# Will this change to a Trainium2 kernel pass its check?

The kernel runs 3 model parts in a row (loftr, wavlm, wan) on the 8 cores of one Trainium2 chip. It is written with Tile and Bass and kept as a source tree under src/, which a build step joins into one file. The check builds it, runs it in the instruction-level simulator with the race detector on, and compares the outputs with a reference. The source before the change passes.

## The change

~~~diff
--- a/src/common/warm.py
+++ b/src/common/warm.py
@@ -1,6 +1,6 @@
 def warm(h, k, bank, count, operand="ident"):
     rhs = k[operand][:, :].unsqueeze(1).to_broadcast([128, 4, 128])
-    for _ in range(min(count, 1)):
+    for _ in range(count):
         ins = h.nc.tensor.matmul(bank[:, :], lhsT=k[operand][:, :], rhs=rhs, start=True, stop=True)
     return h.pe.up(ins)
 def filler(h, k, bank):
--- a/src/schedule.py
+++ b/src/schedule.py
@@ -19,19 +19,26 @@
     return t[:, :, :, :].rearrange(pattern)
 def flat3(t):
     return t[:, :, :].rearrange("p a b -> p (a b)")
-def run(tc, ins, outs):
-    nc = tc.nc
-    arena = Arena(nc)
-    h = Hands(tc)
-    s = Stream(tc)
-    x = Exchange(tc)
-    s.small, s.rows, s.late, s.bias = (Lane(tc, None, n) for n in ("small", "rows", "late", "bias"))
-    k = arena.plan(consts.ROWS)
-    l, w, n = arena.plan(loftr_plan.ROWS), arena.plan(wavlm_plan.ROWS), arena.plan(wan_plan.ROWS)
-    ins = {name: v[:] for name, v in ins.items()}
-    ins["table"] = nc.inline_tensor(consts.table_data(), name="table_in")[:, :]
-    ins["percore"] = nc.inline_tensor(consts.per_core_data().reshape(8 * 128, consts.PER_CORE), name="percore_in")[:, :]
-    y0, y1 = Rows(nc, "y0_all", NA + NB, BF16), Rows(nc, "y1_all", NA, BF16)
+class Program:
+    def __init__(self, tc, ins, outs):
+        nc = tc.nc
+        self.tc, self.outs = tc, outs
+        self.h, self.s, self.x = Hands(tc), Stream(tc), Exchange(tc)
+        arena = Arena(nc)
+        self.k = arena.plan(consts.ROWS)
+        self.l, self.w, self.n = arena.plan(loftr_plan.ROWS), arena.plan(wavlm_plan.ROWS), arena.plan(wan_plan.ROWS)
+        for name in ("small", "rows", "late", "bias"):
+            setattr(self.s, name, Lane(tc, None, name))
+        self.ins = {name: v[:] for name, v in ins.items()}
+        self.ins["table"] = nc.inline_tensor(consts.table_data(), name="table_in")[:, :]
+        per_core = consts.per_core_data().reshape(8 * 128, consts.PER_CORE)
+        self.ins["percore"] = nc.inline_tensor(per_core, name="percore_in")[:, :]
+        self.y0, self.y1 = Rows(nc, "y0_all", NA + NB, BF16), Rows(nc, "y1_all", NA, BF16)
+    def parts(self):
+        return self.h, self.s, self.x, self.k, self.l, self.w, self.n, self.ins
+def loftr_layer(p):
+    h, s, x, k, l, w, n, ins = p.parts()
+    nc = h.nc
     loftr.opening(h, s, k, l, ins)
     with s.block(h, "stream_loftr", small=[s.late]):
         wan_loads.mem_rows(s, n, ins)
@@ -55,6 +62,9 @@
         wan_loads.vector_rows(h, s.late, nc.sync, k["rows2"], ins)
     loftr.closing(h, k, l, n)
     loftr.feed_forward(h, k, l)
+def wavlm_layer(p):
+    h, s, x, k, l, w, n, ins = p.parts()
+    nc = h.nc
     wavlm.project(h, s, k, w, l["l_y"], l["l_y"][:, :, 0:NA])
     window(x, w)
     loftr.rows_out(h, k, l)
@@ -84,6 +94,8 @@
     with s.block(h, "stream_cq3", gate=w["w_parts1"]):
         wan_loads.square(s, n, ins, "cq", range(3, 4))
     wavlm.finish(h, k, w)
+def wan_self_attention(p):
+    h, s, x, k, l, w, n, ins = p.parts()
     wan.input_norm(h, k, n, w)
     x.gather((flat(n["n_ng"]), flat3(n["n_wn"])))
     wan.modulation(h, k, n, 1)
@@ -100,9 +112,13 @@
         wan_loads.square(s, n, ins, "o", range(1, 4))
     wan.self_attention(h, k, n)
     x.scatter((flat(n["n_recv"]), flat(n["n_send"])))
-    x.gather((n["n_kv2g"][:, :, :, :, :].rearrange("p r t a c -> p r (t a c)"), flat3(n["n_kvs2"][:, :, :, :].rearrange("p t a c -> p t (a c)"))),
-             stream="quiet")
+    source = n["n_kvs2"][:, :, :, :].rearrange("p t a c -> p (t a c)")
+    x.gather((n["n_kv2g"][:, :, :, :, :].rearrange("p r t a c -> p r (t a c)"), source), stream="quiet")
     x.settle("quiet")
+def wan_tokens(p):
+    h, s, x, k, l, w, n, ins = p.parts()
+    nc = h.nc
+    y0, y1 = p.y0, p.y1
     wan.keep_warm(h, k, 14)
     wan.spread_rest(h, n)
     wan.zeros(h, n)
@@ -114,6 +130,10 @@
         wan_loads.feed_forward(s, n, ins)
         for rows in (y0, y1):
             rows.clear(s.bias, nc.sync, n["n_zero"])
+def wan_end(p):
+    h, s, x, k, l, w, n, ins = p.parts()
+    nc = h.nc
+    tc, outs, y0, y1 = p.tc, p.outs, p.y0, p.y1
     x.gather(*((flat(n[f"n_hg{c}"]), flat3(n[f"n_h3{c}"])) for c in range(4)))
     x.after(n["n_hg3"][:, :, :, :])
     y0.send(x, l["l_ynat"])
@@ -135,4 +155,11 @@
     for b, y in enumerate(yall):
         dst = outs[2][:, b * 768 : b * 768 + 768].rearrange("(r p) f -> p r f", p=NA)
         (nc.sync, nc.scalar)[b].dma_start(out=dst, in_=y[:, :, :])
+def run(tc, ins, outs):
+    p = Program(tc, ins, outs)
+    loftr_layer(p)
+    wavlm_layer(p)
+    wan_self_attention(p)
+    wan_tokens(p)
+    wan_end(p)
 
~~~

## Review

The diff alters the loop in warm of src/common/warm.py, which now runs count times in place of at most once, and splits run in src/schedule.py into functions. Which lines of src/ call warm, keep_warm or filler, with what bank and what count?

~~~text
$ grep -rnE 'warm\(|filler\(|import.*warm|\.warm' src
src/wan/norm.py:3:from src.common.warm import filler
src/wan/norm.py:15:        out=t["n_n"][:, :, :], kt=KT, n=N, eps=EPS, fill=filler(h, k, h.bank[Wan.SPARE_NORM]), gaps=(5, 8),
src/wan/cross.py:4:from src.common.warm import filler
src/wan/cross.py:24:        fill=filler(h, k, h.bank[Wan.SPARE_CROSS]),
src/wan/output.py:4:from src.common.warm import filler
src/wan/output.py:35:    filler(h, k, h.bank[Wan.SPARE_OUTPUT])(3)
src/wan/layer.py:4:from src.common.warm import warm
src/wan/layer.py:19:def keep_warm(h, k, count, bank=7):
src/wan/layer.py:21:        warm(h, k, h.bank[bank], count)
src/wan/selfatt.py:5:from src.common.warm import filler
src/wan/selfatt.py:30:    fill = filler(h, k, h.bank[Wan.SPARE])
src/wavlm/close.py:4:from src.common.warm import filler
src/wavlm/close.py:12:        out=t["w_c"][:, :, :], kt=KT, n=N, eps=EPS, fill=filler(h, k, h.bank[Wavlm.SPARE_NORM]),
src/wavlm/attend.py:4:from src.common.warm import filler
src/wavlm/attend.py:15:        fill=filler(h, k, h.bank[Wavlm.SPARE]),
src/schedule.py:61:    wan.keep_warm(h, k, 16)
src/schedule.py:76:    wan.keep_warm(h, k, 10)
src/schedule.py:83:    wan.keep_warm(h, k, 8)
src/schedule.py:91:    wan.keep_warm(h, k, 10)
src/schedule.py:98:    wan.keep_warm(h, k, 6, bank=5)
src/schedule.py:106:    wan.keep_warm(h, k, 14)
src/schedule.py:126:    wan.keep_warm(h, k, 12)
src/common/warm.py:1:def warm(h, k, bank, count, operand="ident"):
src/common/warm.py:6:def filler(h, k, bank):
src/common/warm.py:9:            warm(h, k, bank, count)
src/loftr/layer.py:3:from src.common.warm import filler, warm
src/loftr/layer.py:20:        warm(h, k, h.bank[Loftr.SPARE], 7, "ones")
src/loftr/layer.py:46:        warm(h, k, h.bank[Loftr.SPARE], 4)
src/loftr/layer.py:66:        mixed = attend.mix(h, k, t, filler(h, k, h.bank[Loftr.SPARE_LATE]))
src/loftr/layer.py:78:        warm(h, k, h.bank[Loftr.SPARE_LATE], 2)
src/loftr/close.py:4:from src.common.warm import filler
src/loftr/close.py:21:        out=t["l_n"][:, :, :], kt=KT, n=N, eps=EPS, fill=filler(h, k, h.bank[Loftr.SPARE]), gaps=(3, 0),
src/loftr/project.py:4:from src.common.warm import filler
src/loftr/project.py:24:        out=t["l_n"][:, :, :], kt=KT, n=N, eps=EPS, fill=filler(h, k, h.bank[Loftr.SPARE]), gaps=(4, 8),
~~~

The grep listed the calls, among them seven keep_warm calls in src/schedule.py, direct warm calls in src/loftr/layer.py, and filler calls on banks named SPARE in the three layers. What does filler do with a count of zero, which in warm leaves ins unset both before and after?

~~~text
$ cat -n src/common/warm.py | sed -n '1,20p'
1	def warm(h, k, bank, count, operand="ident"):
2	    rhs = k[operand][:, :].unsqueeze(1).to_broadcast([128, 4, 128])
3	    for _ in range(min(count, 1)):
4	        ins = h.nc.tensor.matmul(bank[:, :], lhsT=k[operand][:, :], rhs=rhs, start=True, stop=True)
5	    return h.pe.up(ins)
6	def filler(h, k, bank):
7	    def fill(count):
8	        if count:
9	            warm(h, k, bank, count)
10	    return fill
~~~

Line 8 of src/common/warm.py skips a zero count, and line 5 raises h.pe once, on the last matmul; those lines did not show the semaphore. Hands(tc) and Lane are built in the diff, so how does src/common/lanes.py, likely the home of both, count an up?

~~~text
$ cat -n src/common/lanes.py | sed -n '1,70p'
1	from contextlib import contextmanager
2	LN_EXP, GELU = "natural_log_exp_and_others", "gelu_apprx_tanh_and_others"
3	class Lane:
4	    def __init__(self, tc, engine, name):
5	        self.e, self.sem, self.n, self.held = engine, tc.alloc_semaphore(name), 0, []
6	    def up(self, ins, by=1):
7	        ins.then_inc(self.sem, by)
8	        self.n += by
9	        return self.n
10	    def then(self, ins):
11	        self.wait(self, self.up(ins))
12	        return self.n
13	    def wait(self, lane, count):
14	        if count:
15	            self.e.wait_ge(lane.sem, count)
16	    def holds(self, *tensors, at=None):
17	        self.held.append((at, [t[:] for t in tensors]))
18	class Hands:
19	    def __init__(self, tc):
20	        self.tc, self.nc = tc, tc.nc
21	        nc = tc.nc
22	        self.pe, self.act, self.dve, self.pool = (
23	            Lane(tc, e, n) for e, n in ((nc.tensor, "pe"), (nc.scalar, "act"), (nc.vector, "dve"), (nc.gpsimd, "pool"))
24	        )
25	        self.sp = Lane(tc, nc.sync, "sp")
26	        self.lanes = [self.pe, self.act, self.dve, self.pool, self.sp]
27	        self._me = {}
28	        self.bank = [nc.alloc_psum_tensor(f"bank{i}", [128, 512]) for i in range(8)]
29	    def me(self, engine):
30	        key = str(engine.engine)
31	        if key not in self._me:
32	            self._me[key] = engine.partition_id()
33	        return self._me[key]
34	    def table(self, name):
35	        self.nc.scalar.preload_act_table_set(name)
36	    @contextmanager
37	    def section(self, name, extra=()):
38	        done = {}
39	        lanes = [*self.lanes, *extra]
40	        for lane in lanes:
41	            lane.n, lane.held = 0, []
42	        with self.tc.tile_critical(name=name, done=done):
43	            yield
44	            for lane in lanes:
45	                assert lane.n or not lane.held, f"{name}: {lane.sem} holds tensors but never counts"
46	                if lane.n:
47	                    done[(lane.sem, lane.n)] = []
48	                for at, tensors in lane.held:
49	                    done.setdefault((lane.sem, at or lane.n), []).extend(tensors)
~~~

Lines 6 to 9 of src/common/lanes.py raise the semaphore and n together, once per warm whatever the count, and lines 40 and 41 restart n in each section. Program now builds Arena after Hands, Stream and Exchange. Does Arena in src/common/arena.py place memory at construction or in plan, so that the new order moves an offset?

~~~text
$ cat -n src/common/arena.py | sed -n '1,60p'
1	from concourse import mybir
2	BF16, F32 = mybir.dt.bfloat16, mybir.dt.float32
3	SIZES = dict(W1=73728, W2=46080, WM=27648, WF=9216, CK=16384, AC=38912)
4	def region_starts():
5	    at, out = 0, {}
6	    for name, size in SIZES.items():
7	        out[name] = at
8	        at += size
9	    return out, at
10	STARTS, TOTAL = region_starts()
11	class Arena:
12	    def __init__(self, nc):
13	        self.nc = nc
14	        self.base = -(-nc.sbuf_base // 32) * 32
15	        self.fence = nc.alloc_sbuf_tensor("arena", [128, TOTAL], mybir.dt.uint8, align_bytes=32)
16	        self.placed = {}
17	    def place(self, name, shape, dtype, region, offset=0):
18	        size = mybir.dt.size(dtype)
19	        for n in shape[1:]:
20	            size *= n
21	        assert offset % 32 == 0 and offset + size <= SIZES[region], (name, offset, size, region)
22	        t = self.nc.alloc_sbuf_tensor_at(name, list(shape), dtype, offset=self.base + STARTS[region] + offset)
23	        self.placed[name] = t
24	        return t
25	    def plan(self, rows):
26	        return {name: self.place(name, shape, dtype, region, offset) for name, shape, dtype, region, offset in rows}
~~~

Line 14 of src/common/arena.py takes base from nc.sbuf_base at construction, and line 22 places each tile at base plus a region start and an offset, so SBUF taken by Stream or Exchange in its constructor could now move that base. Which lines of src/ define those classes or allocate memory or semaphores?

~~~text
$ grep -rnE 'class |alloc_|dram_tensor|SPARE|sbuf_base' src
src/wan/norm.py:15:        out=t["n_n"][:, :, :], kt=KT, n=N, eps=EPS, fill=filler(h, k, h.bank[Wan.SPARE_NORM]), gaps=(5, 8),
src/wan/cross.py:24:        fill=filler(h, k, h.bank[Wan.SPARE_CROSS]),
src/wan/output.py:35:    filler(h, k, h.bank[Wan.SPARE_OUTPUT])(3)
src/wan/selfatt.py:30:    fill = filler(h, k, h.bank[Wan.SPARE])
src/wavlm/close.py:12:        out=t["w_c"][:, :, :], kt=KT, n=N, eps=EPS, fill=filler(h, k, h.bank[Wavlm.SPARE_NORM]),
src/wavlm/attend.py:15:        fill=filler(h, k, h.bank[Wavlm.SPARE]),
src/common/arena.py:11:class Arena:
src/common/arena.py:14:        self.base = -(-nc.sbuf_base // 32) * 32
src/common/arena.py:15:        self.fence = nc.alloc_sbuf_tensor("arena", [128, TOTAL], mybir.dt.uint8, align_bytes=32)
src/common/arena.py:22:        t = self.nc.alloc_sbuf_tensor_at(name, list(shape), dtype, offset=self.base + STARTS[region] + offset)
src/common/banks.py:1:class Loftr:
src/common/banks.py:14:    SPARE = 3
src/common/banks.py:15:    SPARE_LATE = 1
src/common/banks.py:16:class Wavlm:
src/common/banks.py:19:    VECTORS, SPARE = 7, 7
src/common/banks.py:20:    OUTPUT, SUM, SQUARES, SPARE_NORM = 2, 6, 7, 2
src/common/banks.py:22:class Wan:
src/common/banks.py:31:    MIX_A, MIX_B, SPARE = 0, 1, 0
src/common/banks.py:32:    OUTPUT, SPARE_OUTPUT = (2, 3), 5
src/common/banks.py:35:    CROSS_SCORES, CROSS_TURNED, CROSS_MIX, SPARE_CROSS = (0, 1, 2), (3, 4), (0, 1), 7
src/common/banks.py:36:    SPARE_NORM = 5
src/common/stream.py:4:class Stream:
src/common/lanes.py:3:class Lane:
src/common/lanes.py:5:        self.e, self.sem, self.n, self.held = engine, tc.alloc_semaphore(name), 0, []
src/common/lanes.py:18:class Hands:
src/common/lanes.py:28:        self.bank = [nc.alloc_psum_tensor(f"bank{i}", [128, 512]) for i in range(8)]
src/common/root.py:1:class Rows:
src/common/root.py:4:        self.all = nc.dram_tensor(name, [8, rows, 768], dtype)
src/common/exchange.py:7:class Exchange:
src/loftr/layer.py:20:        warm(h, k, h.bank[Loftr.SPARE], 7, "ones")
src/loftr/layer.py:46:        warm(h, k, h.bank[Loftr.SPARE], 4)
src/loftr/layer.py:66:        mixed = attend.mix(h, k, t, filler(h, k, h.bank[Loftr.SPARE_LATE]))
src/loftr/layer.py:78:        warm(h, k, h.bank[Loftr.SPARE_LATE], 2)
src/loftr/close.py:21:        out=t["l_n"][:, :, :], kt=KT, n=N, eps=EPS, fill=filler(h, k, h.bank[Loftr.SPARE]), gaps=(3, 0),
src/loftr/project.py:24:        out=t["l_n"][:, :, :], kt=KT, n=N, eps=EPS, fill=filler(h, k, h.bank[Loftr.SPARE]), gaps=(4, 8),
src/build.py:43:class Module:
src/build.py:112:            self.edit(n.lineno, line.index(n.name.encode(), line.index(b"class " if isinstance(n, ast.ClassDef) else b"def ", n.col_offset) + 4), n.name, self.prefix + n.name)
~~~

The list shows alloc_sbuf_ calls in src/ at lines 15 and 22 of src/common/arena.py and nowhere else. In src/common/banks.py Wan.SPARE and MIX_A are both bank 0. Hazard: a repeated warm may write bank 0 under a live MIX_A. How does src/wan/selfatt.py order them?

~~~text
$ cat -n src/wan/selfatt.py | sed -n '1,68p'
1	import math
2	from concourse import bass, mybir
3	from src.common.banks import Wan
4	from src.common import consts, norms, softmax
5	from src.common.warm import filler
6	from src.wan.config import D, EPS, SCALE, VA, VB
7	ALU, ACT = mybir.AluOpType, mybir.ActivationFunctionType
8	BF16 = mybir.dt.bfloat16
9	def scales(h, k, t):
10	    nc, pe, act, dve = h.nc, h.pe, h.act, h.dve
11	    half = h.me(nc.tensor) % 2
12	    sg = t["n_sg"]
13	    done = pe.up(nc.tensor.matmul(h.bank[Wan.KEY_SCALE][:, :], lhsT=k["ones"][0:8, :], rhs=sg[0:8, 0:512], start=True, stop=True))
14	    for u in range(6):
15	        lhsT = sg[0:8, 512 + u * 128 : 640 + u * 128] if u < 4 else sg[0:8, bass.ds(half * 256 + (512 + (u - 4) * 128), 128)]
16	        ins = nc.tensor.matmul(h.bank[Wan.QUERY_SCALE][:, u : u + 1], lhsT=lhsT, rhs=k["ones"][0:8, 0:1], start=True, stop=True)
17	    cols = pe.up(ins)
18	    act.wait(pe, done)
19	    for part in range(2):
20	        keys = slice(part * 256, part * 256 + 256)
21	        dve.wait(act, norms.rsqrt(h, t["n_rk"][:, keys], h.bank[Wan.KEY_SCALE][:, keys], 1.0 / D, EPS))
22	        for i in range(2):
23	            x = t["n_rot"][:, i * 512 + part * 256 : i * 512 + part * 256 + 256]
24	            ins = nc.vector.tensor_tensor(x, x, t["n_rk"][:, keys], ALU.mult)
25	    act.wait(pe, cols)
26	    rq = norms.rsqrt(h, t["n_rq"][:, :], h.bank[Wan.QUERY_SCALE][:, 0:6], 1.0 / D, EPS, factor=math.log(SCALE))
27	    return dve.up(ins), rq
28	def attention(h, k, t, keys, rq):
29	    nc, pe, act, dve = h.nc, h.pe, h.act, h.dve
30	    fill = filler(h, k, h.bank[Wan.SPARE])
31	    rot, p, neg, tot = t["n_rot"], t["n_p"], t["n_neg"], t["n_tot"]
32	    pe.wait(dve, keys)
33	    scored, exps, turned, moved = [], [], {}, {}
34	    for u in range(6):
35	        q = 1024 + u * 128
36	        kcol = 0 if u < 4 else 512
37	        scored.append(pe.up(nc.tensor.matmul(h.bank[Wan.SCORES[u]][:, :], lhsT=rot[:, q : q + 128], rhs=rot[:, kcol : kcol + 512], start=True, stop=True)))
38	    dve.wait(act, rq)
39	    def maximum(u):
40	        dve.wait(pe, scored[u])
41	        dve.then(nc.vector.tensor_reduce(neg[:, u : u + 1], h.bank[Wan.SCORES[u]][:, :], mybir.AxisListType.X, ALU.max, negate=True))
42	        top = dve.up(nc.vector.tensor_tensor(neg[:, u : u + 1], neg[:, u : u + 1], t["n_rq"][:, u : u + 1], ALU.mult))
43	        act.wait(dve, top)
44	        if u >= 3:
45	            act.wait(pe, turned[u - 3])
46	        exps.append(softmax.row_exp(h, h.bank[Wan.SCORES[u]][:, :], p[:, u % 3, :], neg[:, u : u + 1], tot[:, u : u + 1], scale=t["n_rq"][:, u : u + 1]))
47	    def divided(u):
48	        dve.wait(act, exps[u])
49	        dve.then(nc.vector.reciprocal(tot[:, u : u + 1], tot[:, u : u + 1]))
50	        ready.append(dve.up(nc.vector.tensor_scalar(p[:, u % 3, :], p[:, u % 3, :], tot[:, u : u + 1], None, ALU.mult)))
51	    def turn(u):
52	        pe.wait(dve, ready[u])
53	        if u >= 2:
54	            pe.wait(act, moved[u - 2])
55	        view = h.bank[Wan.PROBS_TURNED[u % 2]][:, 0:256].bitcast(BF16)
56	        for rt in range(4):
57	            ins = nc.tensor.transpose(view[:, rt * 128 : rt * 128 + 128], p[:, u % 3, rt * 128 : rt * 128 + 128], k["ident"][:, :])
58	        turned[u] = pe.up(ins)
59	        if u < 4:
60	            fill(2)
61	    def move(u):
62	        act.wait(pe, turned[u])
63	        view = h.bank[Wan.PROBS_TURNED[u % 2]][:, 0:256].bitcast(BF16)
64	        moved[u] = act.up(nc.scalar.copy(t["n_pT"][:, :, u * 128 : u * 128 + 128], view.rearrange("p (r t) -> p r t", r=4)))
65	    ready = []
66	    maximum(0)
67	    maximum(1)
68	    divided(0)
~~~

Lines 51 to 60 of src/wan/selfatt.py put fill(2) behind the transposes of turns 0 to 3, with bank 0 written once there before and twice now; they did not show when MIX_A begins. The diff gives wan_self_attention no nc and splits local names. Does any line of run in src/schedule.py use a name that its new function lacks?

~~~text
$ cat -n src/schedule.py | sed -n '59,138p'
59	    window(x, w)
60	    loftr.rows_out(h, k, l)
61	    wan.keep_warm(h, k, 16)
62	    with s.block(h, "stream_raw", gate=w["w_vn"], small=[s.late]):
63	        wavlm_loads.loads(s, w, ins, ("o",))
64	        wan_loads.mod_columns(h, s, n, ins, 0)
65	        wavlm_loads.ffn_loads(s, w, ins)
66	        wan_loads.slot_columns(h, s, n, ins)
67	        wan_loads.late_small(h, s.late, nc.sync, n, ins)
68	    wavlm.attention(h, k, w)
69	    wavlm.vector_table(h, k, w)
70	    wan.modulation(h, k, n, 0)
71	    x.gather((n["n_modg0"][:, :].rearrange("p (r c) -> p r c", r=8), n["n_msend0"][:, :]))
72	    wavlm.close_attention(h, k, w, l["l_y"], l["l_y"][:, :, 0:NA])
73	    x.gather(*((flat(w[f"w_xg{c}"]), flat3(w[f"w_nb{c}"])) for c in range(2)))
74	    wan.spread(h, k, n)
75	    wan.fold(h, n, range(0, 3))
76	    wan.keep_warm(h, k, 10)
77	    with s.block(h, "stream_mod", gate=w["w_xg1"]):
78	        wan_loads.mod_columns(h, s, n, ins, 1)
79	    wavlm.feed_forward(h, k, w)
80	    x.scatter(*((flat(w[f"w_parts{c}"]), flat(w[f"w_part{c}"])) for c in range(2)))
81	    wan.rope_tables(h, k, n)
82	    wan.fold(h, n, range(3, 6))
83	    wan.keep_warm(h, k, 8)
84	    with s.block(h, "stream_cq3", gate=w["w_parts1"]):
85	        wan_loads.square(s, n, ins, "cq", range(3, 4))
86	    wavlm.finish(h, k, w)
87	    wan.input_norm(h, k, n, w)
88	    x.gather((flat(n["n_ng"]), flat3(n["n_wn"])))
89	    wan.modulation(h, k, n, 1)
90	    x.gather((n["n_modg1"][:, :].rearrange("p (r c) -> p r c", r=8), n["n_msend1"][:, :]))
91	    wan.keep_warm(h, k, 10)
92	    with s.block(h, "stream_cq1", gate=n["n_ng"]):
93	        wan_loads.square(s, n, ins, "cq", range(0, 3))
94	        wan_loads.square(s, n, ins, "o", range(0, 1))
95	    wan.queries_keys(h, k, n)
96	    x.gather((n["n_sg"][:, :], n["n_srow"][:, :]), pattern="R p f -> S (R p) f")
97	    wan.values_rope(h, k, n)
98	    wan.keep_warm(h, k, 6, bank=5)
99	    with s.block(h, "stream_co", gate=n["n_sg"]):
100	        wan_loads.square(s, n, ins, "o", range(1, 4))
101	    wan.self_attention(h, k, n)
102	    x.scatter((flat(n["n_recv"]), flat(n["n_send"])))
103	    x.gather((n["n_kv2g"][:, :, :, :, :].rearrange("p r t a c -> p r (t a c)"), flat3(n["n_kvs2"][:, :, :, :].rearrange("p t a c -> p t (a c)"))),
104	             stream="quiet")
105	    x.settle("quiet")
106	    wan.keep_warm(h, k, 14)
107	    wan.spread_rest(h, n)
108	    wan.zeros(h, n)
109	    wavlm.rows_out(h, k, w)
110	    with s.block(h, "stream_last", gate=n["n_recv"]):
111	        wan_loads.square(s, n, ins, "co", range(0, 4))
112	    wan.token_stages(h, k, n, w)
113	    with s.block(h, "stream_ffn", small=[s.bias]):
114	        wan_loads.feed_forward(s, n, ins)
115	        for rows in (y0, y1):
116	            rows.clear(s.bias, nc.sync, n["n_zero"])
117	    x.gather(*((flat(n[f"n_hg{c}"]), flat3(n[f"n_h3{c}"])) for c in range(4)))
118	    x.after(n["n_hg3"][:, :, :, :])
119	    y0.send(x, l["l_ynat"])
120	    y1.send(x, w["w_ynat"])
121	    gate = nc.sync.keepalive_nop([nc.sync.lower_ap(n["n_hg3"][:, :, :, :])])
122	    with tc.issue_after(gate.ins):
123	        y0.store(nc.sync, outs[0][0 : 8 * NA, :], 0, NA)
124	        y0.store(nc.sync, outs[0][8 * NA :, :], NA, NB)
125	        y1.store(nc.sync, outs[1][:, :])
126	    wan.keep_warm(h, k, 12)
127	    x.settle_all()
128	    wan.feed_forward(h, k, n)
129	    x.scatter(*((flat(n[f"n_parts{c}"]), flat(n[f"n_part{c}"])) for c in range(4)))
130	    wan.finish(h, k, n)
131	    yall = [n[f"n_yall{b}"] for b in range(2)]
132	    x.direct([y[:, :, :] for y in yall], lambda rank: [(y[:, rank, :], n[f"n_ynat{b}"][:, :]) for b, y in enumerate(yall)],
133	             lambda rank: [0], "root")
134	    x.settle_all()
135	    for b, y in enumerate(yall):
136	        dst = outs[2][:, b * 768 : b * 768 + 768].rearrange("(r p) f -> p r f", p=NA)
137	        (nc.sync, nc.scalar)[b].dma_start(out=dst, in_=y[:, :, :])
~~~

The printed lines 59 to 137 show no lost name: lines 87 to 105 use no nc, and 115 to 125 take nc from h, and y0, y1, tc and outs from p. Open: banks shared with a repeated warm, and SPARE is bank 0 beside MIX_A. Which scores, mixes and vectors share each SPARE bank in src/common/banks.py?

~~~text
$ cat -n src/common/banks.py | sed -n '1,36p'
1	class Loftr:
2	    TOKENS = 0
3	    SUM, SQUARES = 1, 2
4	    KEYS, VALUES, QUERIES = 3, (4, 5), 6
5	    KEYS_TURNED, VECTORS = 7, 7
6	    STATES = (0, 1, 2, 3)
7	    BEFORE = (0, 1)
8	    INSIDE, LATE_VECTORS = (4, 5), 6
9	    MIX, MIX_TURNED = (2, 3), 4
10	    OUTPUT = 5
11	    SOURCES = (3, 4)
12	    UP, DOWN = (6, 7), 0
13	    ROWS = 1
14	    SPARE = 3
15	    SPARE_LATE = 1
16	class Wavlm:
17	    KEYS, VALUES, QUERIES = 2, (3, 4), 5
18	    SCORES, TURNED, MIX = (0, 1, 2), (3, 4), (0, 1)
19	    VECTORS, SPARE = 7, 7
20	    OUTPUT, SUM, SQUARES, SPARE_NORM = 2, 6, 7, 2
21	    FOLD, ROWS = 2, 3
22	class Wan:
23	    MEM_TURNED = (0, 1, 2)
24	    MOD, SLOT_BIAS, TABLES = 6, 5, (4, 5)
25	    SUM, SQUARES = 6, 7
26	    PROJECTED = (0, 1, 2, 3)
27	    KEY_SQUARES, QUERY_SQUARES = 4, 5
28	    VALUES = (6, 7)
29	    KEY_SCALE, QUERY_SCALE = 6, 7
30	    SCORES, PROBS_TURNED = (0, 1, 2, 3, 4, 5), (6, 7)
31	    MIX_A, MIX_B, SPARE = 0, 1, 0
32	    OUTPUT, SPARE_OUTPUT = (2, 3), 5
33	    QUERIES, QUERY_SUM = (5, 6), 7
34	    KEYS_TURNED = (3, 4, 2)
35	    CROSS_SCORES, CROSS_TURNED, CROSS_MIX, SPARE_CROSS = (0, 1, 2), (3, 4), (0, 1), 7
36	    SPARE_NORM = 5
~~~

src/common/banks.py makes bank 0 SCORES[0], MIX_A and SPARE of Wan, and bank 7 VECTORS and SPARE of Wavlm. The first is safe to turn(0) by lines 48 and 52 of src/wan/selfatt.py. Which lines of selfatt.py open MIX_A, and does a fill come after it starts?

~~~text
$ cat -n src/wan/selfatt.py | sed -n '65,125p'
65	    ready = []
66	    maximum(0)
67	    maximum(1)
68	    divided(0)
69	    turn(0)
70	    maximum(2)
71	    divided(1)
72	    turn(1)
73	    move(0)
74	    maximum(3)
75	    divided(2)
76	    move(1)
77	    turn(2)
78	    maximum(4)
79	    divided(3)
80	    move(2)
81	    turn(3)
82	    maximum(5)
83	    divided(4)
84	    move(3)
85	    turn(4)
86	    divided(5)
87	    turn(5)
88	    pe.wait(act, moved[3])
89	    for rt in range(4):
90	        ins = nc.tensor.matmul(h.bank[Wan.MIX_A][:, :], lhsT=t["n_v"][:, rt, 0:128], rhs=t["n_pT"][:, rt, 0:512], start=rt == 0, stop=rt == 3)
91	    mixed = pe.up(ins)
92	    move(4)
93	    move(5)
94	    act.wait(pe, mixed)
95	    send = t["n_send"]
96	    act.up(nc.scalar.activation(
97	        send[:, :, 0, :], h.bank[Wan.MIX_A][:, :].rearrange("p (s t) -> p s t", s=8), ACT.Identity, bias=t["n_bslot"][:, VA : VA + 1]))
98	    pe.wait(act, moved[5])
99	    for rt in range(4):
100	        ins = nc.tensor.matmul(h.bank[Wan.MIX_B][:, 0:256], lhsT=t["n_v"][:, rt, 128:256], rhs=t["n_pT"][:, rt, 512:768], start=rt == 0, stop=rt == 3)
101	    dve.wait(pe, pe.up(ins))
102	    src = h.bank[Wan.MIX_B][:, 0:256].rearrange("p (s t) -> p s t", s=4)
103	    for i in range(2):
104	        mask = k["percore"][:, consts.HALF + i : consts.HALF + i + 1]
105	        ins = nc.vector.tensor_scalar(send[:, 4 * i : 4 * i + 4, 1, :], src, t["n_bslot"][:, VB : VB + 1], mask, ALU.add, ALU.mult)
106	    dve.up(ins)
~~~

Lines 81 to 91 of src/wan/selfatt.py put the last fill, in turn(3), ahead of MIX_A on tensor in the same list, so bank 0 is closed there. Other users pass fill= from src/wavlm/attend.py, src/wavlm/close.py, src/wan/cross.py, src/wan/norm.py, src/loftr/close.py and src/loftr/project.py; src/loftr/layer.py:66 hands a filler on by position, and src/wan/output.py:35 calls one at once. Where is each fill run, and with what count?

~~~text
$ grep -rnE 'fill\(|fill=|fill,|gaps|Wavlm\.VECTORS|bank\[7\]|SPARE|LATE_VECTORS' src
src/wan/norm.py:15:        out=t["n_n"][:, :, :], kt=KT, n=N, eps=EPS, fill=filler(h, k, h.bank[Wan.SPARE_NORM]), gaps=(5, 8),
src/wan/cross.py:24:        fill=filler(h, k, h.bank[Wan.SPARE_CROSS]),
src/wan/output.py:35:    filler(h, k, h.bank[Wan.SPARE_OUTPUT])(3)
src/wan/layer.py:53:        h.act.holds(w["w_c"], w["w_sq"], w["w_rs"], h.bank[7])
src/wan/selfatt.py:30:    fill = filler(h, k, h.bank[Wan.SPARE])
src/wan/selfatt.py:60:            fill(2)
src/wavlm/layer.py:17:        vectors.turn(h, k["vecs2"], k["rows2"], 0, ROWS_USED, k["ident"], h.bank[Wavlm.VECTORS])
src/wavlm/layer.py:18:        h.pe.holds(k["rows2"], k["ident"], h.bank[7])
src/wavlm/layer.py:19:        h.dve.holds(k["vecs2"], h.bank[7])
src/wavlm/layer.py:28:        h.pe.holds(*_names(t, "kg", "qbd", "pos", "p", "vn", "pT"), k["ident"], k["flip"], *h.bank[0:5], h.bank[7])
src/wavlm/close.py:12:        out=t["w_c"][:, :, :], kt=KT, n=N, eps=EPS, fill=filler(h, k, h.bank[Wavlm.SPARE_NORM]),
src/wavlm/attend.py:15:        fill=filler(h, k, h.bank[Wavlm.SPARE]),
src/common/warm.py:7:    def fill(count):
src/common/banks.py:8:    INSIDE, LATE_VECTORS = (4, 5), 6
src/common/banks.py:14:    SPARE = 3
src/common/banks.py:15:    SPARE_LATE = 1
src/common/banks.py:19:    VECTORS, SPARE = 7, 7
src/common/banks.py:20:    OUTPUT, SUM, SQUARES, SPARE_NORM = 2, 6, 7, 2
src/common/banks.py:31:    MIX_A, MIX_B, SPARE = 0, 1, 0
src/common/banks.py:32:    OUTPUT, SPARE_OUTPUT = (2, 3), 5
src/common/banks.py:35:    CROSS_SCORES, CROSS_TURNED, CROSS_MIX, SPARE_CROSS = (0, 1, 2), (3, 4), (0, 1), 7
src/common/banks.py:36:    SPARE_NORM = 5
src/common/attend.py:11:    fill(3)
src/common/attend.py:34:                fill(1)
src/common/norms.py:6:def center_and_scale(h, *, x, xb, ready, ones, banks, c, sq, rs, out, kt, n, eps, fill=lambda n: None, gaps=(3, 5)):
src/common/norms.py:14:    fill(gaps[0])
src/common/norms.py:23:    fill(gaps[1])
src/loftr/layer.py:20:        warm(h, k, h.bank[Loftr.SPARE], 7, "ones")
src/loftr/layer.py:36:        used = [*h.bank[0:6], h.bank[7]]
src/loftr/layer.py:46:        warm(h, k, h.bank[Loftr.SPARE], 4)
src/loftr/layer.py:53:        vectors.turn(h, k["vecs"], t["l_vrows"], 12, 36, k["ident"], h.bank[Loftr.LATE_VECTORS])
src/loftr/layer.py:66:        mixed = attend.mix(h, k, t, filler(h, k, h.bank[Loftr.SPARE_LATE]))
src/loftr/layer.py:78:        warm(h, k, h.bank[Loftr.SPARE_LATE], 2)
src/loftr/close.py:21:        out=t["l_n"][:, :, :], kt=KT, n=N, eps=EPS, fill=filler(h, k, h.bank[Loftr.SPARE]), gaps=(3, 0),
src/loftr/project.py:24:        out=t["l_n"][:, :, :], kt=KT, n=N, eps=EPS, fill=filler(h, k, h.bank[Loftr.SPARE]), gaps=(4, 8),
src/loftr/attend.py:51:    fill(3)
src/loftr/attend.py:57:    fill(1)
~~~

The list shows fills in src/common/attend.py at lines 11 and 34, in src/common/norms.py at 14 and 23, and in src/loftr/attend.py at 51 and 57. Hazard: fill(3) of attend.py now writes its spare bank three times, bank 7 for Wavlm. What stands around lines 11 and 34 on tensor, and does a wait on pe depend on the number?

~~~text
$ cat -n src/common/attend.py | sed -n '1,60p'
1	from concourse import mybir
2	from src.common import softmax
3	BF16 = mybir.dt.bfloat16
4	def weights(h, k, *, score, banks, p, pT, neg, total, turn_banks, fill):
5	    nc, pe, act, dve = h.nc, h.pe, h.act, h.dve
6	    scored = []
7	    for b, bank in enumerate(banks):
8	        for i in range(2):
9	            ins = score(2 * b + i, bank[:, i * 256 : (i + 1) * 256])
10	        scored.append(pe.up(ins))
11	    fill(3)
12	    done = {}
13	    exps = {}
14	    def maxima(b):
15	        dve.wait(pe, scored[b])
16	        top = softmax.row_max(h, banks[b][:, :].rearrange("p (a r) -> p a r", a=2), neg[:, 2 * b : 2 * b + 2])
17	        act.wait(dve, top)
18	        for pair in (2 * b, 2 * b + 1):
19	            src = banks[b][:, (pair % 2) * 256 : (pair % 2) * 256 + 256]
20	            exps[pair] = softmax.row_exp(h, src, p[:, pair, :], neg[:, pair : pair + 1], total[:, pair : pair + 1])
21	    def normal(b):
22	        dve.wait(act, exps[2 * b + 1])
23	        return softmax.divide(h, p, total, slice(2 * b, 2 * b + 2))
24	    maxima(0)
25	    maxima(1)
26	    ready = [normal(0)]
27	    maxima(2)
28	    ready += [normal(1), normal(2)]
29	    for part, bank in enumerate(turn_banks):
30	        view = bank[:, 0:384].bitcast(BF16)
31	        for i in range(3):
32	            pair = part * 3 + i
33	            if pair in (2, 4):
34	                fill(1)
35	            pe.wait(dve, ready[pair // 2])
36	            for rt in range(2):
37	                at = (i * 2 + rt) * 128
38	                ins = nc.tensor.transpose(view[:, at : at + 128], p[:, pair, rt * 128 : (rt + 1) * 128], k["ident"][:, :])
39	        turned = pe.up(ins)
40	        lane, copy = (act, nc.scalar.copy) if part else (dve, nc.vector.tensor_copy)
41	        lane.wait(pe, turned)
42	        done[part] = (lane, lane.up(copy(pT[:, part * 6 : part * 6 + 6, :], view.rearrange("p (a t) -> p a t", t=128))))
43	    return done
~~~

Lines 7 to 11 of src/common/attend.py take the scored counts before fill(3), and the waits use values that pe.up returned, so the number of matmuls alters no wait there. Still open: keep_warm, line 19 of src/wan/layer.py, which runs 6 to 16 matmuls now. Is bank 7 or 5 held until its last matmul, and are the tiles it reads held too?

~~~text
$ cat -n src/wan/layer.py | sed -n '1,60p'
1	from src.common.banks import Wan
2	from src.common import ffn
3	from src.common.lanes import GELU
4	from src.common.warm import warm
5	from src.wan import close, cross, crosskv, mod, norm, output, qkv, queries, rope, selfatt
6	from src.wan.config import B_UP, KA, KB, QA, QB, UP_ROWS, UP_TILES
7	def _names(t, *ns):
8	    return [t["n_" + n] for n in ns]
9	def cond(h, k, t):
10	    with h.section("wan_cond"):
11	        mod.silu(h, k, t)
12	        h.act.holds(t["n_mods"], k["vecs"])
13	        h.dve.holds(*_names(t, "sc", "mods"), k["vecs"])
14	def modulation(h, k, t, part):
15	    with h.section(f"wan_mod{part}"):
16	        mod.columns(h, k, t, h.bank[Wan.MOD], part)
17	        h.pe.holds(*_names(t, f"wmod{part}", "sc"), h.bank[Wan.MOD])
18	        h.dve.holds(t[f"n_msend{part}"], k["vecs2"], h.bank[Wan.MOD])
19	def keep_warm(h, k, count, bank=7):
20	    with h.section("warm"):
21	        warm(h, k, h.bank[bank], count)
22	        h.pe.holds(k["ident"], h.bank[bank])
23	def mem_columns(h, k, t):
24	    with h.section("wan_mem"):
25	        crosskv.turn_mem(h, k, t, [h.bank[b] for b in Wan.MEM_TURNED])
26	        h.pe.holds(*_names(t, "mem", "memT"), k["ident"], *h.bank[0:3])
27	        h.act.holds(t["n_memT"], h.bank[1])
28	        h.dve.holds(t["n_memT"], h.bank[0], h.bank[2])
29	def spread(h, k, t):
30	    with h.section("wan_spread"):
31	        mod.slot_bias(h, k, t, h.bank[Wan.SLOT_BIAS], mod.spread(h, t, 0))
32	        h.pe.holds(*_names(t, "raw", "mod0"), h.bank[5])
33	        h.dve.holds(*_names(t, "mod0", "modg0", "mods", "bslot", "btmp"), k["vecs2"], k["percore"], h.bank[5])
34	def spread_rest(h, t):
35	    with h.section("wan_spread_rest"):
36	        mod.spread(h, t, 1)
37	        h.dve.holds(*_names(t, "modg1", "mods"))
38	def fold(h, t, rows):
39	    with h.section("wan_fold"):
40	        mod.fold(h, t, rows)
41	        h.act.holds(*_names(t, "raw", "mods", "junk32"))
42	        h.dve.holds(*_names(t, "raw", "mods", "wf", "junk32"))
43	def rope_tables(h, k, t):
44	    with h.section("wan_tables"):
45	        rope.tables(h, k, t, [h.bank[b] for b in Wan.TABLES])
46	        h.pe.holds(t["n_dup"], k["ident"], *h.bank[4:6])
47	        h.act.holds(t["n_cs"], h.bank[5])
48	        h.dve.holds(*_names(t, "csn", "dup", "cs"), h.bank[4])
49	def input_norm(h, k, t, w):
50	    with h.section("wan_input"):
51	        norm.input_norm(h, k, t, w, lambda i: None)
52	        h.pe.holds(w["w_y"], w["w_sq"], k["ones"], *h.bank[6:8])
53	        h.act.holds(w["w_c"], w["w_sq"], w["w_rs"], h.bank[7])
54	        h.dve.holds(w["w_y"], w["w_c"], w["w_rs"], t["n_wn"], *h.bank[6:8])
55	def queries_keys(h, k, t):
56	    with h.section("wan_qk"):
57	        qkv.project(h, k, t)
58	        h.pe.holds(*_names(t, "ng", "wf", "sqr"), k["cols"], *h.bank[0:6])
59	        h.act.holds(*_names(t, "sqr", "bslot"), *h.bank[0:6])
60	        h.dve.holds(*_names(t, "kq", "bslot"), k["vecs2"], *h.bank[0:6])
~~~

In src/wan/layer.py keep_warm is one section that holds k["ident"] and its bank on pe, and warm raises pe on the last matmul. Left open are the bodies of Stream and Exchange, lines 38 to 54 of src/schedule.py, the norm, cross, output and loftr fills, and src/build.py. Does the changed kernel pass the check?

## Verdict

1. The change makes warm issue count matmuls where it issued one, and splits run into Program and five functions.
2. Counts: src/common/warm.py line 5 still raises pe once, on the last matmul; src/common/lanes.py lines 6-9 add one to n. Waits on the values that pe.up returned keep their numbers.
3. Bank 0 in src/wan/selfatt.py: lines 48, 50 and 52 put exp 0 ahead of turn(0), so ahead of its fill; lines 81 to 91 put the last fill ahead of MIX_A on tensor. Closed: the added writes sit beside the old one.
4. src/common/attend.py: scored is taken before fill(3) at line 11; fill(1) is unchanged. Closed for counts.
5. keep_warm: src/wan/layer.py lines 19-22 hold ident and the bank to the last pe count of the section (lanes.py lines 44-49). Closed.
6. Memory: src/common/arena.py line 14 reads sbuf_base after Stream and Exchange now, but the grep for alloc_ found no SBUF allocation in src/ outside that file. Semaphores keep their order in the diff. A tile from another call in those constructors stays open, likely harmless.
7. Names: src/schedule.py lines 59-137 lose none; lines 38-54 were not printed.
8. The risk that weighs most is a fill over a live bank in the unread norm, cross, output and loftr files. The first matmul already overwrote the bank there; the repeats follow directly on tensor, before the increment. It likely comes out clean.

Forecast: passes.

## The check

~~~text
tile_stack_loftr_wavlm_wan.py: 46 modules, 2165 lines
Relative error of output 0 in the simulator: 3.018e-03
Relative error of output 1 in the simulator: 8.437e-03
Relative error of output 2 in the simulator: 8.076e-03
1 passed
~~~

## What the pass rests on

The check passed, with relative errors of 3.018e-03, 8.437e-03 and 8.076e-03 on the three outputs. The order that weighs most is the wait of line 52 in src/wan/selfatt.py ahead of fill(2) on bank 0. Do lib/concourse's lines on RaceCondition show whether it judges by order or by overlap in time?

~~~text
$ grep -rnE 'RaceCondition|race_detect|RaceDetector|happens.before|vector.clock' lib/concourse
(library or docs, not printed)
~~~

The grep pointed to lib/concourse/race_detector.pyi, with a PsumBankConflict at line 44 and a RaceDetector at line 112; those lines did not show whether it judges by order or by time. What do the docstrings from line 41 on say that PsumBankConflict covers, and how are accesses compared?

~~~text
$ cat -n lib/concourse/race_detector.pyi | sed -n '36,115p'
(library or docs, not printed)
~~~

The docstring of PsumBankConflict in lib/concourse/race_detector.pyi covers two engines that use the same 32-partition quadrant of a PSUM bank without any order between them, reads included and whether or not the bytes overlap, so judgement is likely by order. What does the check report when fill(2) moves ahead of the wait on ready in src/wan/selfatt.py?

The wait pe.wait(dve, ready[u]) at line 52 of src/wan/selfatt.py guards the repeated warm matmuls on bank 0, which is also SCORES[0]. It makes tensor stay behind the exp of block 0 on act and the maximum on dve, because ready[0] follows exps[0]. With fill(2) issued ahead of that wait, tensor overwrites bank 0 while dve and act still may read the scores of block 0, and nothing orders those accesses. The kernel should fail with a race on the PSUM bank.

~~~diff
--- a/src/wan/selfatt.py
+++ b/src/wan/selfatt.py
@@ -49,6 +49,8 @@
         dve.then(nc.vector.reciprocal(tot[:, u : u + 1], tot[:, u : u + 1]))
         ready.append(dve.up(nc.vector.tensor_scalar(p[:, u % 3, :], p[:, u % 3, :], tot[:, u : u + 1], None, ALU.mult)))
     def turn(u):
+        if u < 4:
+            fill(2)
         pe.wait(dve, ready[u])
         if u >= 2:
             pe.wait(act, moved[u - 2])
@@ -56,8 +58,6 @@
         for rt in range(4):
             ins = nc.tensor.transpose(view[:, rt * 128 : rt * 128 + 128], p[:, u % 3, rt * 128 : rt * 128 + 128], k["ident"][:, :])
         turned[u] = pe.up(ins)
-        if u < 4:
-            fill(2)
     def move(u):
         act.wait(pe, turned[u])
         view = h.bank[Wan.PROBS_TURNED[u % 2]][:, 0:256].bitcast(BF16)
~~~

The build likely succeeds and the run stops with RaceCondition or its PsumBankConflict on bank0, between a tensor matmul of the warm in turn(0) and a read of SCORES[0] by vector or scalar.

~~~text
tile_stack_loftr_wavlm_wan.py: 46 modules, 2165 lines
E   concourse.bass_interp.WorkerRaceCondition: Worker process crashed during simulation: 1 (exit code 1), 3 (exit code 1), 4 (exit code 1), 5 (exit code 1), 6 (exit code 1), 7 (exit code 1), 8 (exit code 1)
E   Worker 1 raised bass_rust.PsumBankConflict: PSUM bank conflict (core 0): PE WRITE(bank0) and the earlier DVE READ(bank0) both use PSUM bank 0, partitions 0-31, and nothing orders them: the earlier instruction is DVE instruction #130 and engine PE is only synchronized with DVE instructions through #129. Two engines may not access one 2048-byte PSUM bank within the same 32-partition quadrant at the same time, reads included and whether or not their bytes overlap (here partitions 0-127 on DVE and 0-127 on PE): the bank is one single-ported RAM per partition and the hardware does not arbitrate. On trn2 the NEFF runs to completion and NRT reports TRAINIUM_NC_ERROR_TYPE_PSUM_COLLISION (NRT_EXEC_COMPLETED_WITH_ERR, code 1004), a colliding read can return corrupted data and a colliding Activation or DVE write is mostly dropped; measured for every pairing of a PE write, an Activation read or write and a DVE read or write in one block, clean across quadrants and across banks. Order the two with a semaphore wait, or put them on different banks. (neuron-cc's scheduler fences such pairs, in a
E   Prior Instruction I-3824 : DVE TensorReduce wait:S[pe]>=102 out=[dt.float32@timed_kernel/n_neg_250_set:[[6, 128], [1, 1]]] in=[dt.float32@bank0_set:[[512, 128], [1, 512]]] op=AluOpType.max axis=AxisListType.X negate=True  update:S[dve]++1 layer=timed_kernel
E   Current Instruction I-3839 :  PE Matmult out=[dt.float32@bank0_set:[[512, 128], [1, 512]]] in=[dt.bfloat16@timed_kernel/ident_94_set:[[128, 128], [0, 4], [1, 128]], dt.bfloat16@timed_kernel/ident_94_set:[[128, 128], [1, 128]]] start_tensor_calc=True stop_tensor_calc=True tile_size=(128, 128) tile_position=(0, 0)  layer=timed_kernel
E   Prior READ AP: PhysicalAccessPattern(ap=[[512, 128], [1, 512]], offset=0, dtype=dt.float32, dynamic_ap_info=None, memref='bank0', memsetref='bank0_set', shape_register=None, bass_ap=None)
E   Current WRITE AP: PhysicalAccessPattern(ap=[[512, 128], [1, 512]], offset=0, dtype=dt.float32, dynamic_ap_info=None, memref='bank0', memsetref='bank0_set', shape_register=None, bass_ap=None)
E   Prior Instruction Traceback:
E     File "test_sim_stack_loftr_wavlm_wan.py", line 1161, in test_tile_stack_loftr_wavlm_wan
E       _rtest()
E     File "test_sim_stack_loftr_wavlm_wan.py", line 867, in test_tile_stack_loftr_wavlm_wan
E       _ret = tile_stack_loftr_wavlm_wan_kernel(tc, ins, outs)
E     File "src/main.py:17, in tile_stack_loftr_wavlm_wan_kernel
E       schedule__run(tc, ins, outs)
E     File "src/schedule.py:162, in schedule__run
E       schedule__wan_self_attention(p)
E     File "src/schedule.py:113, in schedule__wan_self_attention
E       wan_layer__self_attention(h, k, n)
E     File "src/wan/layer.py:75, in wan_layer__self_attention
E       wan_selfatt__attention(h, k, t, keys, rq)
E     File "src/wan/selfatt.py:66, in wan_selfatt__attention
E       maximum(0)
E     File "src/wan/selfatt.py:41, in maximum
E       dve.then(nc.vector.tensor_reduce(neg[:, u : u + 1], h.bank[common_banks__Wan.SCORES[u]][:, :], wan_selfatt__mybir.AxisListType.X, wan_selfatt__ALU.max, negate=True))
E   Current Instruction Traceback:
E     File "test_sim_stack_loftr_wavlm_wan.py", line 1161, in test_tile_stack_loftr_wavlm_wan
E       _rtest()
E     File "test_sim_stack_loftr_wavlm_wan.py", line 867, in test_tile_stack_loftr_wavlm_wan
E       _ret = tile_stack_loftr_wavlm_wan_kernel(tc, ins, outs)
E     File "src/main.py:17, in tile_stack_loftr_wavlm_wan_kernel
E       schedule__run(tc, ins, outs)
E     File "src/schedule.py:162, in schedule__run
E       schedule__wan_self_attention(p)
E     File "src/schedule.py:113, in schedule__wan_self_attention
E       wan_layer__self_attention(h, k, n)
E     File "src/wan/layer.py:75, in wan_layer__self_attention
E       wan_selfatt__attention(h, k, t, keys, rq)
E     File "src/wan/selfatt.py:69, in wan_selfatt__attention
E       turn(0)
E     File "src/wan/selfatt.py:53, in turn
E       fill(2)
...
E       common_warm__warm(h, k, bank, count)
E     File "src/common/warm.py:4, in common_warm__warm
E       ins = h.nc.tensor.matmul(bank[:, :], lhsT=k[operand][:, :], rhs=rhs, start=True, stop=True)
E   (The other workers' errors are in this exception's `raised`, and on stderr.)
1 failed
~~~

## Why

In src/common/warm.py the repeated matmuls stand together on tensor, and pe is raised once, on the last, so the counts that pe.up returns are unchanged. In src/wan/selfatt.py the fill writes bank 0, which is also SCORES[0]; in turn(0) it stands behind pe.wait(dve, ready[u]), and ready[0] follows exps[0] and the maximum. The changed kernel passed. With fill(2) moved ahead of that wait, the run stopped with PsumBankConflict: the PE write in turn(0) against the earlier, unordered DVE read in maximum(0). That run tests the place of this fill, not the number of matmuls, the fills in other files or the split of run. In these runs, the fill on bank 0 passed behind the wait on ready[0] and failed ahead of it.

Read before the verdict: src/common/warm.py:1-20, src/common/lanes.py:1-70, src/common/arena.py:1-60, src/wan/selfatt.py:1-68, src/schedule.py:59-138, src/common/banks.py:1-36, src/wan/selfatt.py:65-125, src/common/attend.py:1-60, src/wan/layer.py:1-60.
